# Will this change to a Trainium2 kernel pass its check?

The kernel runs 3 model parts in a row (falcon, hunyuan, whisper) on the 8 cores of one Trainium2 chip. It is written with Tile and Bass and kept as a source tree under src/, which a build step joins into one file. The check builds it, runs it in the instruction-level simulator with the race detector on, and compares the outputs with a reference. The source before the change passes.

## The change

~~~diff
--- a/src/common/exchange.py
+++ b/src/common/exchange.py
@@ -1,23 +1,34 @@
+import itertools
 import concourse.bass as bass
 from concourse.replica_groups import get_cc_xor_peer_info
 from concourse.tile import Entry
 from concourse.libnrt import get_dma_mask_from_physical, logical_to_physical_core_id
 from src.common.types import CORES, GROUP, POOL_, SP_
+_COUNT = itertools.count()
 PAIR_ENTRY = Entry(first=tuple(((core ^ 1, 0),) for core in range(128)), own="first")
 def all_gather(env, dst, src, repeat, sizes=None):
     _broadcast(env, dst, src, repeat=repeat, sizes=sizes)
 def all_to_all(env, dst, src, rearrange, sizes=None):
     _broadcast(env, dst, src, rearrange=rearrange, sizes=sizes)
 def _broadcast(env, dst, src, **how):
-    with env.tc.collective(replica_groups=GROUP, shared_outs=[dst], sems=1) as cc:
-        inc = cc.remote_dma_broadcast_einops(dst, src, remote_sem=cc.sems[0], **how)
-        cc.wait_inc(cc.sems[0], inc, acquire=[dst])
+    nc, tc = env.nc, env.tc
+    arrived, sent = _semaphores(tc)
+    done = {}
+    with tc.tile_critical(done=done):
+        send = nc.gpsimd.remote_dma_broadcast_einops(dst, src, remote_sem=arrived, local_sem=sent, **how)
+        done |= {(arrived, send.ins.remote_sem_inc()): [_whole(dst)], (sent, nc.gpsimd.remote_dma_broadcast_local_sem_inc): [_whole(src)]}
 def swap_with_pair(env, dst, src):
-    with env.tc.collective(replica_groups=GROUP, shared_outs=[dst], sems=1, entry=PAIR_ENTRY) as cc:
-        for arm in env.tc.SwitchCoreId([POOL_], n=128):
+    nc, tc = env.nc, env.tc
+    arrived, sent = _semaphores(tc)
+    with tc.tile_critical(done={(arrived, 16): [_whole(dst)], (sent, 16): [_whole(src)]}):
+        for arm in nc.gpsimd.switch_core_id(n=128):
             to = get_cc_xor_peer_info(arm.logical, 1)
-            cc.remote_dma(dst, src, remote_sem=cc.sems[0], pid=to.peer_pid, routing_id=to.peer_routing_id, dma_engine_mask=to.peer_dma_mask)
-        cc.wait_inc(cc.sems[0], _bits(to.peer_dma_mask), acquire=[dst], expected_ns=3000)
+            nc.gpsimd.remote_dma(dst, src, remote_sem=arrived, local_sem=sent, pid=to.peer_pid, routing_id=to.peer_routing_id, dma_engine_mask=to.peer_dma_mask)
+def _whole(ap):
+    return ap.tensor.ap()
+def _semaphores(tc):
+    count = next(_COUNT)
+    return tc.alloc_semaphore(f"arrived{count}"), tc.alloc_semaphore(f"sent{count}")
 def to_rank0(env, whole, pieces):
     with env.tc.collective(replica_groups=GROUP, shared_outs=[whole], sems=1, alternate_barrier_sems=True) as cc:
         for arm in env.tc.SwitchCoreId([POOL_], n=128):
--- a/src/falcon/attn.py
+++ b/src/falcon/attn.py
@@ -13,7 +13,7 @@
             _unit(env, 2 * n + i, half, mix[:, QT * half : QT * half + QT, i, :])
     mixT = env.tile("f.mixT", [128, 8, 128], BF)
     _transposed(env, n, mix, mixT)
-    mixG = kept[f"f.mixG{n}"] = env.tile("f.mixG", [128, 8, 128], BF)
+    mixG = kept[f"f.mixG{n}"] = env.tile(f"f.mixG{n}", [128, 8, 128], BF)
     all_to_all(env, mixG[:], mixT[:], "R p S f -> S p R f")
 def _unit(env, h, half, mix):
     nc, c = env.nc, env.consts
--- a/src/falcon/mlp.py
+++ b/src/falcon/mlp.py
@@ -37,7 +37,7 @@
                 nc.tensor.matmul(ps[:, who, c], lhsT=hid[:, m, 1 - who, :], rhs=w[m // k][:, m % k, c], start=m == 0 and who == 0, stop=m == C.FT - 1)
     part = env.tile("f.part", [128, width], BF)
     nc.scalar.copy(out=part[:], in_=ps[:, 0, :])
-    got = kept[f"f.got{n}"] = env.tile("f.got", [128, width], BF)
+    got = kept[f"f.got{n}"] = env.tile(f"f.got{n}", [128, width], BF)
     swap_with_pair(env, got[:], part[:])
     nc.vector.tensor_tensor(out=x2[:, side], in0=ps[:, 1, :], in1=x2[:, side], op=ALU.add)
 def finish(env, n):
--- a/src/falcon/plan.py
+++ b/src/falcon/plan.py
@@ -22,14 +22,14 @@
     Buf("f.rec", 32, "f.attn", "f.attn", bufs=2),
     Buf("f.mix", C.TT * 128 * 2, "f.attn", "f.attn", bufs=2),
     Buf("f.mixT", 2048, "f.attn", "f.out", bufs=2),
-    Buf("f.mixG", 2048, "f.attn", "f.out", bufs=2),
+    *(Buf(f"f.mixG{n}", 2048, "f.norm", "f.out") for n in range(2)),
     Buf("f.xo", 4096, "f.attn", "f.out"),
     Buf("f.x2", 8192, "f.out", "h.norm"),
     Buf("f.xn2", 4096, "f.norm2", "f.norm2"),
-    Buf("f.h2T", 2 * 4096, "f.norm2", "f.up"),
+    Buf("f.h2T", 2 * 4096, "f.out", "f.up"),
     Buf("f.hid", C.FT * 256 * 2, "f.up", "h.norm"),
     Buf("f.part", 2048, "f.down", "h.norm", bufs=2),
-    Buf("f.got", 2048, "f.down", "h.norm", bufs=2),
+    *(Buf(f"f.got{n}", 2048 if n == 0 else 1024, "f.norm2", "h.norm") for n in range(3)),
     Buf("f.y0", 4096, "f.down", "h.out"),
 ]
 BANKS = [
--- a/src/hunyuan/mlp.py
+++ b/src/hunyuan/mlp.py
@@ -34,7 +34,7 @@
                 nc.tensor.matmul(ps[:, who, 0:width], lhsT=hid[:, m, 1 - who, :], rhs=w[m // 8][:, m % 8, :], start=m == 0 and who == 0, stop=m == C.FT - 1)
         part = env.tile("h.part", [C.N, width], BF)
         nc.vector.tensor_tensor(out=part[:], in0=ps[:, 0, 0:width], in1=gate[:, c], op=ALU.mult)
-        got = env.tile("h.got", [C.N, width], BF)
+        got = env.tile(f"h.got{i}", [C.N, width], BF)
         swap_with_pair(env, got[:], part[:])
         ff = env.tile("h.ff", [C.N, width], F32)
         nc.vector.tensor_tensor(out=ff[:], in0=ps[:, 1, 0:width], in1=gate[:, c], op=ALU.mult)
--- a/src/hunyuan/plan.py
+++ b/src/hunyuan/plan.py
@@ -16,8 +16,8 @@
     Buf("h.memT", 4096, "f.norm2", "f.norm2"),
     Buf("h.ck", 1024, "f.norm2", "f.up"),
     Buf("h.cv", 712, "f.norm2", "f.up"),
-    Buf("h.ckG", 8192, "f.norm2", "h.cross"),
-    Buf("h.cvG", 8 * 712, "f.norm2", "h.cross"),
+    Buf("h.ckG", 8192, "f.out", "h.cross"),
+    Buf("h.cvG", 8 * 712, "f.out", "h.cross"),
     Buf("h.rms.sq", 1408, "f.norm2", "h.qkv", bufs=2),
     Buf("h.rms.ss", 64, "f.norm2", "h.qkv", bufs=3),
     Buf("h.rms.out", 704, "f.norm2", "h.qkv", bufs=2),
@@ -28,7 +28,7 @@
     Buf("h.ln.mv", 32, "f.down", "h.norm2", bufs=2),
     Buf("h.xn", 2 * C.D, "h.norm", "h.norm2"),
     Buf("h.hT", C.KT * C.N * 2, "h.norm", "h.norm"),
-    Buf("h.hG", 8 * C.KT * C.N * 2, "h.norm", "h.qkv"),
+    Buf("h.hG", 8 * C.KT * C.N * 2, "f.norm2", "h.qkv"),
     *(Buf(f"h.{n}{h}", C.T * 2, "h.norm", "h.attn") for n in "qk" for h in range(C.MINE)),
     Buf("h.v", 8 * C.MINE * (C.HD + 1) * 2, "h.norm", "h.attn"),
     *(Buf(f"h.mz{i}", 3 * C.AUG * 2, "h.norm", "h.attn") for i in range(3)),
@@ -36,7 +36,7 @@
     Buf("h.rec", 32, "h.attn", "h.cross", bufs=2),
     Buf("h.mix", C.QT * C.HD * 2, "h.attn", "h.attn", bufs=2),
     Buf("h.mixT", 8 * C.MINE * C.N * 2, "h.attn", "h.out"),
-    Buf("h.mixG", 8 * C.MINE * C.N * 2, "h.attn", "h.out"),
+    Buf("h.mixG", 8 * C.MINE * C.N * 2, "h.norm", "h.out"),
     Buf("h.x1", 4 * C.D, "h.out", "h.co"),
     Buf("h.x1b", 2 * C.D, "h.out", "h.cq"),
     Buf("h.x1T", C.KT * C.N * 2, "h.out", "h.cq"),
@@ -46,10 +46,10 @@
     Buf("h.cmix", 2 * C.D, "h.cross", "h.co"),
     Buf("h.cmixT", C.KT * C.N * 2, "h.co", "h.co"),
     Buf("h.x2", 4 * C.D, "h.co", "h.end"),
-    Buf("h.h2T", 2 * C.KT * C.N * 2, "h.norm2", "h.up"),
+    Buf("h.h2T", 2 * C.KT * C.N * 2, "h.out", "h.up"),
     Buf("h.hid", C.FT * 2 * C.N * 2, "h.up", "h.down"),
     Buf("h.part", 1024, "h.down", "h.end", bufs=2),
-    Buf("h.got", 1024, "h.down", "h.end", bufs=2),
+    *(Buf(f"h.got{i}", 1024, "h.norm2", "h.end") for i in range(3)),
     Buf("h.ff", 2048, "h.down", "h.end", bufs=2),
     Buf("h.y1", 2 * C.D, "h.down", "h.end"),
 ]
--- a/src/whisper/attn.py
+++ b/src/whisper/attn.py
@@ -13,8 +13,8 @@
     for h in range(count):
         env.nc.tensor.transpose(out=ps[:, h, :], in_=x[:, C.HD * h : C.HD * h + C.HD], identity=env.consts.ident[: C.N, : C.N])
     return ps
-def _gathered(env, mix):
-    mixG = env.tile("w.mixG", [C.N, 8, C.COLS], BF)
+def _gathered(env, mix, which):
+    mixG = env.tile(f"w.mixG{which}", [C.N, 8, C.COLS], BF)
     all_gather(env, mixG[:], mix[:].rearrange("p h d -> p (h d)"), "R p f -> S p R f")
     return mixG
 def operands(env):
@@ -65,7 +65,7 @@
         nc.tensor.matmul(po[:, h, :], lhsT=p[:, h, :], rhs=v[:, h, :], start=True, stop=True)
     mix = env.tile("w.mix", [C.N, C.MINE, C.HD], BF)
     softmax.divide(env, mix[:], po[:], env.tile("w.rec", [128, 4], F32))
-    return _gathered(env, mix)
+    return _gathered(env, mix, 0)
 def cross_attention(env, hT):
     nc, kept = env.nc, env.kept
     ck, cv = kept["w.ck"], kept["w.cv"]
@@ -95,5 +95,5 @@
         for t in range(C.MT):
             nc.tensor.matmul(po[:, h, :], lhsT=p[:, t // 4, C.N * (t % 4) : C.N * (t % 4) + C.N], rhs=cv[:, t, h, :], start=t == 0, stop=t == C.MT - 1)
     softmax.divide(env, mix[:], po[:], env.tile("w.rec", [128, 4], F32))
-    return _gathered(env, mix)
+    return _gathered(env, mix, 1)
 
--- a/src/whisper/out.py
+++ b/src/whisper/out.py
@@ -38,7 +38,7 @@
     accumulate(env, ps[:], pairs)
     y = env.tile("w.y", [C.N, C.PART], BF)
     nc.scalar.copy(out=y[:], in_=ps[:])
-    yG = env.tile("w.yG", [C.N, 8, C.PART], BF)
+    yG = env.tile(f"w.yG{which}", [C.N, 8, C.PART], BF)
     all_gather(env, yG[:], y[:], "R p f -> S p R f")
     nc.vector.tensor_tensor(out=out, in0=x, in1=yG[:].rearrange("p r c -> p (r c)"), op=ALU.add)
 
--- a/src/whisper/plan.py
+++ b/src/whisper/plan.py
@@ -11,8 +11,8 @@
     Buf("w.cv", C.MT * C.MINE * (C.HD + 1) * 2, "f.out", "w.cross"),
     Buf("w.eighth", 32, "f.out", "w.mlp"),
     Buf("w.y", 2 * C.PART, "w.out", "w.out2"),
-    Buf("w.yG", 2 * C.D, "w.out", "w.out2"),
-    Buf("w.x", 2 * C.D, "h.end", "w.out"),
+    *(Buf(f"w.yG{i}", 2 * C.D, "h.out", "w.out2") for i in range(2)),
+    Buf("w.x", 2 * C.D, "h.out", "w.out"),
     Buf("w.ln.stats", 96, "w.self", "w.mlp"),
     Buf("w.ln.mv", 32, "w.self", "w.mlp", bufs=2),
     Buf("w.xn", 2 * C.D, "w.self", "w.mlp"),
@@ -26,7 +26,7 @@
     Buf("w.cp", C.MT * C.N * 2, "w.cross", "w.cross", bufs=3),
     Buf("w.rec", 32, "w.self", "w.cross", bufs=2),
     Buf("w.mix", 2 * C.COLS, "w.self", "w.out2", bufs=2),
-    Buf("w.mixG", 16 * C.COLS, "w.self", "w.out2", bufs=2),
+    *(Buf(f"w.mixG{i}", 16 * C.COLS, "h.out", "w.out2") for i in range(2)),
     Buf("w.mixall", 2 * C.D, "w.out", "w.out2"),
     Buf("w.mixT", C.KT * C.N * 2, "w.out", "w.out2"),
     Buf("w.x1", 4 * C.D, "w.out", "w.out2"),
@@ -34,10 +34,10 @@
     Buf("w.hid", 2 * C.FF_CORE, "w.mlp", "w.mlp"),
     Buf("w.hidT", C.FT * C.N * 2, "w.mlp", "w.mlp"),
     Buf("w.part", 2 * C.D, "w.mlp", "w.end"),
-    Buf("w.parts", 2 * C.D, "w.end", "w.end"),
+    Buf("w.parts", 2 * C.D, "h.out", "w.end"),
     Buf("w.sum", 4 * C.PART, "w.end", "w.end"),
     Buf("w.y2", 2 * C.PART, "w.end", "w.end"),
-    Buf("w.y2G", 2 * C.D, "w.end", "w.end"),
+    Buf("w.y2G", 2 * C.D, "h.out", "w.end"),
 ]
 BANKS = [
     Bank("w.vps", 7),
~~~

## Review

The diff replaces cc collectives by raw remote DMAs inside tile_critical and edits the lifetimes of many Buf entries. Where are the exchange functions called in src/, so that peers' writes can be followed?

~~~text
$ grep -rnE 'Buf\b.*(class|import|=)|class |def tile|def phase|env\.phase|\.enter\(|all_gather|all_to_all|swap_with_pair|to_rank0|tile_critical|PHASES' src
src/main.py:9:def tile_stack_falcon_hunyuan_whisper_kernel(tc, ins, outs):
src/hunyuan/norm.py:1:from src.common.exchange import all_gather
src/hunyuan/norm.py:16:    all_gather(env, hG[:].rearrange("p r k t -> p r (k t)"), hT[:].rearrange("p k t -> p (k t)"), "R p f -> S p R f")
src/hunyuan/mem.py:1:from src.common.exchange import all_gather
src/hunyuan/mem.py:40:    all_gather(env, ckG[:].rearrange("p r h k -> p r (h k)"), ck[:].rearrange("p h k -> p (h k)"), "R p f -> S p R f")
src/hunyuan/mem.py:41:    all_gather(env, cvG[:].rearrange("p r t c -> p r (t c)"), cv[:].rearrange("p t h c -> p (t h c)"), "R p f -> S p R f")
src/hunyuan/mlp.py:1:from src.common.exchange import swap_with_pair
src/hunyuan/mlp.py:38:        swap_with_pair(env, got[:], part[:])
src/hunyuan/attn.py:2:from src.common.exchange import all_to_all
src/hunyuan/attn.py:21:    all_to_all(env, flat(mixG), flat(mixT), "R p S f -> S p R f")
src/hunyuan/plan.py:8:    Buf("h.silu", 64, "f.norm2", "f.norm2", bufs=3),
src/hunyuan/plan.py:15:    Buf("h.mem", 2048, "f.norm2", "f.norm2", bufs=2),
src/hunyuan/plan.py:21:    Buf("h.rms.sq", 1408, "f.norm2", "h.qkv", bufs=2),
src/hunyuan/plan.py:22:    Buf("h.rms.ss", 64, "f.norm2", "h.qkv", bufs=3),
src/hunyuan/plan.py:23:    Buf("h.rms.out", 704, "f.norm2", "h.qkv", bufs=2),
src/hunyuan/plan.py:24:    Buf("h.rms2.sq", C.D, "h.cq", "h.cq", bufs=2),
src/hunyuan/plan.py:25:    Buf("h.rms2.ss", 32, "h.cq", "h.cq", bufs=2),
src/hunyuan/plan.py:26:    Buf("h.rms2.out", C.D // 2, "h.cq", "h.cq", bufs=2),
src/hunyuan/plan.py:27:    Buf("h.ln.stats", 96, "f.down", "h.norm2", bufs=2),
src/hunyuan/plan.py:28:    Buf("h.ln.mv", 32, "f.down", "h.norm2", bufs=2),
src/hunyuan/plan.py:35:    Buf("h.p", 8 * C.T, "h.attn", "h.attn", bufs=3),
src/hunyuan/plan.py:36:    Buf("h.rec", 32, "h.attn", "h.cross", bufs=2),
src/hunyuan/plan.py:37:    Buf("h.mix", C.QT * C.HD * 2, "h.attn", "h.attn", bufs=2),
src/hunyuan/plan.py:45:    Buf("h.cp", 8 * C.N * 2, "h.cross", "h.cross", bufs=4),
src/hunyuan/plan.py:51:    Buf("h.part", 1024, "h.down", "h.end", bufs=2),
src/hunyuan/plan.py:52:    Buf("h.got", 1024, "h.down", "h.end", bufs=2),
src/hunyuan/plan.py:53:    Buf("h.ff", 2048, "h.down", "h.end", bufs=2),
src/hunyuan/mod.py:1:from src.common.exchange import all_gather
src/hunyuan/mod.py:27:    all_gather(env, whole[:, :].rearrange("(p r) f -> p r f", p=1), row[:], "R p f -> S p R f")
src/hunyuan/finish.py:1:from src.common.exchange import store_on_rank0, to_rank0
src/hunyuan/finish.py:6:    to_rank0(env, whole[:, :], lambda rank: [(whole[C.N * rank : C.N * rank + C.N, :], env.kept["h.y1"][:])])
src/hunyuan/out.py:1:from src.common.exchange import swap_with_pair
src/hunyuan/out.py:68:    swap_with_pair(env, h2T[:, 1, :, :], h2T[:, 0, :, :])
src/whisper/mlp.py:1:from src.common.exchange import all_gather, all_to_all
src/whisper/mlp.py:30:    all_to_all(env, parts[:], part[:], "R p S f -> S p R f")
src/whisper/mlp.py:36:    all_gather(env, y2G[:], y2[:], "R p f -> S p R f")
src/whisper/attn.py:2:from src.common.exchange import all_gather
src/whisper/attn.py:18:    all_gather(env, mixG[:], mix[:].rearrange("p h d -> p (h d)"), "R p f -> S p R f")
src/whisper/plan.py:8:    Buf("w.mem", 4 * C.D, "f.out", "h.co", bufs=2),
src/whisper/plan.py:17:    Buf("w.ln.mv", 32, "w.self", "w.mlp", bufs=2),
(87 lines in all)
~~~

It showed eleven calls of the exchange functions, among them src/hunyuan/mod.py:27 (a gather into a tensor named whole) and src/hunyuan/out.py:68 (h2T as both source and destination), but the falcon users were cut off. Which common lines define the exchange, Buf and tile?

~~~text
$ grep -rnE 'all_gather\(|all_to_all\(|swap_with_pair\(|def |class |to_rank0\(|PHASE|"f\.norm"' src/common
src/common/headnorm.py:3:def head_rms(env, name, ps, eps):
src/common/transpose.py:2:def to_columns(env, bank, out, blocks, scale=None, bias=None, on_act=False):
src/common/transpose.py:13:def leave(env, out, ps, scale=None, bias=None, on_act=False):
src/common/arena.py:9:class Buf:
src/common/arena.py:16:class Bank:
src/common/arena.py:21:def pack(bufs, stages, limit=SBUF_BYTES, tries=200):
src/common/arena.py:38:def _place(names, sizes, spans):
src/common/arena.py:48:class Arena:
src/common/arena.py:49:    def __init__(self, tc, stack, bufs, banks, stages):
src/common/arena.py:56:    def tile(self, name, shape, dtype):
src/common/arena.py:60:    def bank(self, name, shape, dtype):
src/common/arena.py:63:def _view(pool, name, shape, dtype, size, bufs, offset):
src/common/arena.py:71:def dtype_size(dtype):
src/common/stream.py:5:def bufs(first, last):
src/common/stream.py:7:class Stream:
src/common/stream.py:8:    def __init__(self, env):
src/common/stream.py:10:    def load(self, src, shape):
src/common/stream.py:14:    def slot(self, shape):
src/common/stream.py:16:    def fill(self, part, src):
src/common/stream.py:18:def rows(w, first, count, cols=None):
src/common/biasrows.py:4:def bufs(first, last):
src/common/biasrows.py:6:class BiasRows:
src/common/biasrows.py:7:    def __init__(self, env):
src/common/biasrows.py:12:    def add(self, key, *sources):
src/common/biasrows.py:22:    def pair(self, key, tokens, columns, scale=None):
src/common/consts.py:6:def bufs(first, last):
src/common/consts.py:15:class Consts:
src/common/consts.py:21:    def eps(self, value):
src/common/consts.py:24:def build(env):
src/common/vectors.py:2:class Columns:
src/common/vectors.py:3:    def __init__(self, env, name):
src/common/vectors.py:5:    def add(self, key, src, width=P):
src/common/vectors.py:12:    def build(self, load=None):
src/common/env.py:4:class Env:
src/common/env.py:14:    def tile(self, name, shape, dtype):
src/common/env.py:16:    def bank(self, name, shape, dtype):
src/common/matmul.py:1:def accumulate(env, out, pairs):
src/common/matmul.py:5:def accumulate_chunks(env, outs, pairs):
src/common/exchange.py:7:def all_gather(env, dst, src, repeat, sizes=None):
src/common/exchange.py:9:def all_to_all(env, dst, src, rearrange, sizes=None):
(63 lines in all)
~~~

The first look showed src/main.py:9 as the kernel entry. Where does it run the stages, and where does it build the environment in which the tiles live?

~~~text
$ cat -n src/main.py | sed -n '1,60p'
1	from contextlib import ExitStack
2	from src import schedule
3	from src.common.env import Env
4	from src.falcon import config as falcon
5	from src.hunyuan import config as hunyuan
6	from src.whisper import config as whisper
7	def input_shard_spec():
8	    return {**falcon.SHARDS, **hunyuan.SHARDS, **whisper.SHARDS}
9	def tile_stack_falcon_hunyuan_whisper_kernel(tc, ins, outs):
10	    with ExitStack() as stack:
11	        env = Env(tc, tc.nc, ins, outs, schedule.arena(tc, stack))
12	        schedule.run(env)
~~~

The second look put Buf, pack and Arena in src/common/arena.py; main.py lines 11 and 12 build Env and call schedule.arena and schedule.run. How does arena.py place a Buf from its first and last stage, and what does _view allocate for its bytes?

~~~text
$ cat -n src/common/arena.py | sed -n '1,75p'
1	import math
2	import random
3	from dataclasses import dataclass
4	import concourse.bass as bass
5	ALIGN = 32
6	BANK = 2048
7	SBUF_BYTES = 212_000
8	@dataclass(frozen=True)
9	class Buf:
10	    name: str
11	    size: int
12	    first: str
13	    last: str
14	    bufs: int = 1
15	@dataclass(frozen=True)
16	class Bank:
17	    name: str
18	    at: int
19	    banks: int = 1
20	    bufs: int = 1
21	def pack(bufs, stages, limit=SBUF_BYTES, tries=200):
22	    order = {s: i for i, s in enumerate(stages)}
23	    spans = {b.name: (order[b.first], order[b.last]) for b in bufs}
24	    sizes = {b.name: -(-b.size // ALIGN) * ALIGN * b.bufs for b in bufs}
25	    best = None
26	    for n in range(tries):
27	        dice = random.Random(n)
28	        weight = {b.name: sizes[b.name] * (1 + (n > 0) * dice.random()) for b in bufs}
29	        whole = {b.name: spans[b.name][1] - spans[b.name][0] >= len(stages) - 1 for b in bufs}
30	        where = _place(sorted(sizes, key=lambda b: (not whole[b], -weight[b], b)), sizes, spans)
31	        peak = max(where[b] + sizes[b] for b in where)
32	        if best is None or peak < best[0]:
33	            best = peak, where
34	        if peak <= limit:
35	            break
36	    assert best[0] <= limit, f"arena: needs {best[0]} bytes of {limit}"
37	    return best[1]
38	def _place(names, sizes, spans):
39	    placed, where = [], {}
40	    for name in names:
41	        (lo, hi), size, at = spans[name], sizes[name], 0
42	        for start, end, first, last in sorted(placed):
43	            if first <= hi and lo <= last and start < at + size and at < end:
44	                at = end
45	        placed.append((at, at + size, lo, hi))
46	        where[name] = at
47	    return where
48	class Arena:
49	    def __init__(self, tc, stack, bufs, banks, stages):
50	        self.bufs = {b.name: b for b in bufs}
51	        self.banks = {b.name: b for b in banks}
52	        assert len(self.bufs) == len(bufs) and len(self.banks) == len(banks), "arena: a name is used twice"
53	        self.where = pack(bufs, stages)
54	        self.sbuf = stack.enter_context(tc.tile_pool(name="arena", bufs=1))
55	        self.psum = stack.enter_context(tc.tile_pool(name="banks", bufs=1, space=bass.MemoryType.PSUM))
56	    def tile(self, name, shape, dtype):
57	        b = self.bufs[name]
58	        size = -(-b.size // ALIGN) * ALIGN
59	        return _view(self.sbuf, name, shape, dtype, size, b.bufs, self.where[name])
60	    def bank(self, name, shape, dtype):
61	        b = self.banks[name]
62	        return _view(self.psum, name, shape, dtype, b.banks * BANK, b.bufs, b.at * BANK)
63	def _view(pool, name, shape, dtype, size, bufs, offset):
64	    count = math.prod(shape[1:])
65	    assert count * dtype_size(dtype) <= size, f"arena: {name} {shape} does not fit {size} bytes"
66	    label = name.replace(".", "_")
67	    flat = pool.tile([128, size // dtype_size(dtype)], dtype, name=label, tag=label, bufs=bufs, offset=offset)
68	    names = "abcd"[: len(shape) - 1]
69	    spread = f"p ({' '.join(names)}) -> p {' '.join(names)}"
70	    return flat[0 : shape[0], 0:count].rearrange(spread, **dict(zip(names, shape[1:])))
71	def dtype_size(dtype):
72	    return 2 if "bfloat16" in str(dtype) else 4
~~~

The file main.py names, src/schedule.py, sets the order of stages. Which functions run, and in which order, so that the first and last stages of the changed Bufs can be compared?

~~~text
$ cat -n src/schedule.py | sed -n '1,75p'
1	from src.common import biasrows, consts, stream
2	from src.common.arena import Arena
3	from src.common.biasrows import BiasRows
4	from src.common.stream import Stream
5	from src.falcon import attn as f_attn
6	from src.falcon import finish as f_finish
7	from src.falcon import mlp as f_mlp
8	from src.falcon import norm as f_norm
9	from src.falcon import out as f_out
10	from src.falcon import plan as f_plan
11	from src.falcon import prepare as f_prepare
12	from src.falcon import qkv as f_qkv
13	from src.hunyuan import attn as h_attn
14	from src.hunyuan import cross as h_cross
15	from src.hunyuan import finish as h_finish
16	from src.hunyuan import mem as h_mem
17	from src.hunyuan import mlp as h_mlp
18	from src.hunyuan import mod as h_mod
19	from src.hunyuan import norm as h_norm
20	from src.hunyuan import out as h_out
21	from src.hunyuan import plan as h_plan
22	from src.hunyuan import prepare as h_prepare
23	from src.hunyuan import qkv as h_qkv
24	from src.whisper import attn as w_attn
25	from src.whisper import layer as w_layer
26	from src.whisper import mem as w_mem
27	from src.whisper import mlp as w_mlp
28	from src.whisper import out as w_out
29	from src.whisper import plan as w_plan
30	from src.whisper import prepare as w_prepare
31	STAGES = [*f_plan.STAGES, *h_plan.STAGES, *w_plan.STAGES]
32	def buffers():
33	    first, last = STAGES[0], STAGES[-1]
34	    shared = [*consts.bufs(first, last), *biasrows.bufs(first, last), *stream.bufs(first, last)]
35	    return [*shared, *f_plan.BUFS, *h_plan.BUFS, *w_plan.BUFS]
36	def arena(tc, stack):
37	    return Arena(tc, stack, buffers(), [*f_plan.BANKS, *h_plan.BANKS, *w_plan.BANKS], STAGES)
38	def run(env):
39	    consts.build(env)
40	    env.stream = Stream(env)
41	    env.rows = BiasRows(env)
42	    f_norm.load(env, [0, 1])
43	    f_prepare.run(env)
44	    f_qkv.load(env, "q")
45	    f_norm.load(env, [2, 3])
46	    f_qkv.load(env, "k")
47	    f_qkv.load(env, "v")
48	    f_norm.run(env, [0, 1])
49	    f_norm.run(env, [2, 3])
50	    f_norm.load(env, [4, 5, 6, 7])
51	    f_prepare.score_operands(env)
52	    f_qkv.queries_keys(env, 0, 0, 256)
53	    f_qkv.queries_keys(env, 0, 256, 256)
54	    f_qkv.values(env, range(0, 4))
55	    f_norm.run(env, [4, 5, 6, 7])
56	    f_prepare.rows(env)
57	    f_out.load(env)
58	    f_qkv.queries_keys(env, 0, 512, 512)
59	    f_qkv.values(env, range(4, 8))
60	    f_attn.pair(env, 0)
61	    f_qkv.queries_keys(env, 1, 0, 512)
62	    f_qkv.queries_keys(env, 1, 512, 512)
63	    f_attn.pair(env, 1)
64	    h_mod.load(env)
65	    h_mem.load(env)
66	    w_prepare.run(env)
67	    w_mem.load(env)
68	    w_mem.begin(env)
69	    w_mem.fetch(env, 0)
70	    f_mlp.load_up(env)
71	    w_mem.piece(env, 0)
72	    f_out.run(env)
73	    f_out.norm(env)
74	    h_prepare.run(env)
75	    h_mod.run(env)
~~~

The diff moves f.mixG, f.got and f.h2T in src/falcon/plan.py. Which other falcon buffers are listed there with their sizes and stages, as neighbours and possible earlier tenants of those bytes?

~~~text
$ cat -n src/falcon/plan.py | sed -n '1,50p'
1	from src.common.arena import Bank, Buf
2	from src.falcon import config as C
3	STAGES = ["f.norm", "f.qkv", "f.attn", "f.out", "f.norm2", "f.up", "f.down", "f.end"]
4	BUFS = [
5	    Buf("f.vrows", 256, "f.norm", "f.norm"),
6	    Buf("f.vcols", 512, "f.norm", "f.down"),
7	    Buf("f.x", 4096, "f.norm", "f.norm", bufs=4),
8	    Buf("f.xn", 4096, "f.norm", "f.norm", bufs=5),
9	    *(Buf(f"f.w{n}", C.KT * C.COLS * 2, "f.norm", "f.attn") for n in "qkv"),
10	    Buf("f.ln.stats", 96, "f.norm", "f.norm2", bufs=2),
11	    Buf("f.ln.mv", 32, "f.norm", "f.norm2", bufs=3),
12	    Buf("f.hT", C.KT * C.T * 2, "f.norm", "f.attn"),
13	    *(Buf(f"f.{n}{h}", C.T * 2, "f.norm", "f.attn") for n in "qk" for h in range(C.HEADS)),
14	    Buf("f.alibi", 2048, "f.norm", "f.norm"),
15	    Buf("f.alibi_part", 3 * 2048, "f.norm", "f.norm"),
16	    Buf("f.slope", 32, "f.norm", "f.norm", bufs=2),
17	    Buf("f.iota", 2048, "f.norm", "f.norm"),
18	    Buf("f.v", C.TT * C.HEADS * (C.HD + 1) * 2, "f.norm", "f.attn"),
19	    *(Buf(f"f.mz{i}", 4 * (C.ROW_MAX + 1) * 2, "f.norm", "f.attn") for i in range(3)),
20	    Buf("f.early", 32, "f.attn", "f.attn", bufs=2),
21	    Buf("f.p", 8 * 1024, "f.attn", "f.attn", bufs=3),
22	    Buf("f.rec", 32, "f.attn", "f.attn", bufs=2),
23	    Buf("f.mix", C.TT * 128 * 2, "f.attn", "f.attn", bufs=2),
24	    Buf("f.mixT", 2048, "f.attn", "f.out", bufs=2),
25	    Buf("f.mixG", 2048, "f.attn", "f.out", bufs=2),
26	    Buf("f.xo", 4096, "f.attn", "f.out"),
27	    Buf("f.x2", 8192, "f.out", "h.norm"),
28	    Buf("f.xn2", 4096, "f.norm2", "f.norm2"),
29	    Buf("f.h2T", 2 * 4096, "f.norm2", "f.up"),
30	    Buf("f.hid", C.FT * 256 * 2, "f.up", "h.norm"),
31	    Buf("f.part", 2048, "f.down", "h.norm", bufs=2),
32	    Buf("f.got", 2048, "f.down", "h.norm", bufs=2),
33	    Buf("f.y0", 4096, "f.down", "h.out"),
34	]
35	BANKS = [
36	    Bank("f.vps", 7),
37	    Bank("f.tr", 0, bufs=2),
38	    Bank("f.mm", 2, bufs=2),
39	    Bank("f.sA", 4, bufs=2),
40	    Bank("f.sC", 6, bufs=2),
41	    Bank("f.pv", 0),
42	    Bank("f.row", 1),
43	    Bank("f.mt", 1),
44	    Bank("f.o", 2, bufs=2),
45	    Bank("f.tr2", 4, bufs=2),
46	    Bank("f.up", 0, bufs=4),
47	    Bank("f.dn0", 0, banks=4),
48	    Bank("f.dn1", 4, banks=2),
49	    Bank("f.dn2", 2, banks=2),
50	]
~~~

arena.py lines 38 to 47 let Bufs share bytes only if their stages do not overlap, and line 36 refuses more than 212000 bytes. Hazards: the peak in f.norm, where f.mixG0 and f.mixG1 are new; peers writing a dst still held by an earlier tenant; counts on arrived. What are the config constants and shared buffers behind these sizes?

~~~text
$ grep -rnE 'falcon/config.py:|^(T|TT|HD|KT|COLS|HEADS|ROW_MAX|FT|QT|MINE|N|D|P|AUG|MT|PART|FF_CORE)\b.*=|Buf\(.*(first, last|f\.norm"|f\.out", "f\.out|f\.out", "w)|^(SLOT|SLOTS|SIZE|COUNT|BYTES|RING|BUFS|KEEP)\w* =' src
src/hunyuan/config.py:1:T = 768
src/hunyuan/config.py:2:N = 96
src/hunyuan/config.py:3:D = 1408
src/hunyuan/config.py:4:KT = D // 128
src/hunyuan/config.py:5:HEADS = 16
src/hunyuan/config.py:6:MINE = 2
src/hunyuan/config.py:7:HD = 88
src/hunyuan/config.py:8:COLS = MINE * HD
src/hunyuan/config.py:10:FF_CORE = FF // 2
src/hunyuan/config.py:11:FT = FF_CORE // 128
src/hunyuan/config.py:17:ROW_MAX = 96
src/hunyuan/config.py:18:AUG = 97
src/hunyuan/config.py:19:QT = T // 128
src/hunyuan/attn.py:8:QT = Q // 128
src/hunyuan/plan.py:4:BUFS = [
src/hunyuan/mod.py:5:PART = C.MOD // 3
src/hunyuan/out.py:10:SLOTS = [(k, min(2, C.KT - k)) for k in range(0, C.KT, 2)]
src/whisper/config.py:1:N = 96
src/whisper/config.py:2:D = 1280
src/whisper/config.py:3:KT = D // 128
src/whisper/config.py:4:MINE = 3
src/whisper/config.py:5:HD = 64
src/whisper/config.py:6:COLS = MINE * HD
src/whisper/config.py:8:MT = MEM // 128
src/whisper/config.py:9:FF_CORE = 5120 // 8
src/whisper/config.py:10:FT = FF_CORE // 128
src/whisper/config.py:13:ROW_MAX = 64
src/whisper/config.py:14:AUG = 65
src/whisper/config.py:16:PART = D // 8
src/whisper/plan.py:4:BUFS = [
src/whisper/plan.py:5:    Buf("w.vrows", 256, "f.out", "f.out"),
src/whisper/plan.py:6:    Buf("w.vcols", 512, "f.out", "w.mlp"),
src/whisper/plan.py:10:    Buf("w.ck", C.MINE * C.MEM * 2, "f.out", "w.cross"),
src/whisper/plan.py:11:    Buf("w.cv", C.MT * C.MINE * (C.HD + 1) * 2, "f.out", "w.cross"),
src/whisper/plan.py:12:    Buf("w.eighth", 32, "f.out", "w.mlp"),
src/common/stream.py:3:SLOT = 8192
src/common/stream.py:4:SLOTS = 8
src/common/stream.py:6:    return [Buf("w.ring", SLOT, first, last, bufs=SLOTS)]
src/common/biasrows.py:5:    return [Buf("c.rows", 2 * WIDTH, first, last)]
src/common/consts.py:8:        Buf("c.ident", 256, first, last),
(73 lines in all)
~~~

schedule.py lines 48 to 73 run f_norm well before f_attn and f_out, and among the changed destinations f.mixG0 and f.mixG1 start in f.norm, f.h2T in f.out. Which tiles does f_norm hold, and does f_norm.run read a Buf whose last stage is f.norm?

~~~text
$ cat -n src/falcon/norm.py | sed -n '1,50p'
1	from src.common.norms import center_scale, mean_rstd
2	from src.common.transpose import to_columns
3	from src.common.types import BF
4	from src.falcon import config as C
5	def load(env, tiles):
6	    for t in tiles:
7	        x = env.tile("f.x", [128, C.D], BF)
8	        env.nc.sync.dma_start(out=x[:], in_=env.ins["falcon_x"][128 * t : 128 * t + 128, :])
9	        env.kept[f"f.x{t}"] = x
10	def run(env, tiles):
11	    if "f.hT" not in env.kept:
12	        env.kept["f.hT"] = env.tile("f.hT", [128, C.KT, C.T], BF)
13	    hT, cols = env.kept["f.hT"], env.kept["f.cols"]
14	    block = []
15	    for t in tiles:
16	        x = env.kept.pop(f"f.x{t}")
17	        mv = mean_rstd(env, "f.ln", x[:], 128, C.D, C.EPS)
18	        xn = env.tile("f.xn", [128, C.D], BF)
19	        center_scale(env, xn[:], x[:], mv, 128)
20	        block.append(xn)
21	    side = slice(128 * tiles[0], 128 * tiles[-1] + 128)
22	    for k in range(C.KT):
23	        to_columns(env, "f.tr", hT[:, k, side], [n[:, 128 * k : 128 * k + 128] for n in block],
24	                   cols["g_a"][:, k : k + 1], cols["b_a"][:, k : k + 1], on_act=k % 4 != 0)
~~~

norm.py lines 7 to 24 show f.x and f.xn used within its load and run, and plan.py gives both the stage f.norm; f.mixG0 now overlaps that stage, so pack must keep the bytes apart. WIDTH stayed unread. For the counts: which lib lines define tile_critical with done, alloc_semaphore, remote_sem_inc and the local increment of the sends?

~~~text
$ grep -rnE 'def tile_critical|def alloc_semaphore|remote_sem_inc\b|remote_dma_broadcast_local_sem_inc|def remote_dma\b|def get_cc_xor_peer_info|def switch_core_id|entry_barrier|def remote_dma_broadcast_einops|def _remote_arriv|peer_dma_mask' lib/concourse
(library or docs, not printed)
~~~

That is answered in part: lib/concourse/tile_rust.pyi:734 and :849 and lib/concourse/bass.py:811 define the calls, and integration.py:427 shows local_sem_inc used as a number per send. What does tile_critical promise about done, its counts, fresh semaphores and remote writes?

~~~text
$ cat -n lib/concourse/tile_rust.pyi | sed -n '849,928p'
(library or docs, not printed)
~~~

The diff now waits for 16 on the pair's semaphore, where the old line used the bits of to.peer_dma_mask. lib/concourse/replica_groups.py:536 and 551 hold the mask. How many engines does that mask name for the peer at core xor 1?

~~~text
$ cat -n lib/concourse/replica_groups.py | sed -n '525,600p'
(library or docs, not printed)
~~~

The hazard of an early peer write turns on which exchange comes first and on what its send depends. The diff names src/falcon/attn.py as the first all_to_all. Which instructions feed mixT, and does f.mixG0 or f.mixG1 come from its own tile in each pair?

~~~text
$ cat -n src/falcon/attn.py | sed -n '1,75p'
1	from src.common import softmax
2	from src.common.exchange import all_to_all
3	from src.common.transpose import leave
4	from src.common.types import ALU, BF, F32
5	from src.falcon import config as C
6	Q = 512
7	QT = Q // 128
8	def pair(env, n):
9	    kept = env.kept
10	    mix = env.tile("f.mix", [128, C.TT, 2, C.HD], BF)
11	    for i in range(2):
12	        for half in range(2):
13	            _unit(env, 2 * n + i, half, mix[:, QT * half : QT * half + QT, i, :])
14	    mixT = env.tile("f.mixT", [128, 8, 128], BF)
15	    _transposed(env, n, mix, mixT)
16	    mixG = kept[f"f.mixG{n}"] = env.tile("f.mixG", [128, 8, 128], BF)
17	    all_to_all(env, mixG[:], mixT[:], "R p S f -> S p R f")
18	def _unit(env, h, half, mix):
19	    nc, c = env.nc, env.consts
20	    q, k, v = env.kept["f.q"][h], env.kept["f.k"][h], env.kept["f.v"]
21	    first = Q * half
22	    mz = env.kept["f.mz"].next()
23	    early = env.tile("f.early", [128, QT], F32)
24	    for i in range(QT):
25	        n = first + 128 * i + 128
26	        for a in range(0, n, 512):
27	            b = min(a + 512, n)
28	            ps = env.bank("f.sA", [128, 512], F32)
29	            nc.tensor.matmul(ps[:, 0 : b - a], lhsT=q[:, n - 128 : n], rhs=k[:, a:b], start=True, stop=b < n)
30	            if b == n:
31	                nc.tensor.matmul(ps[:, b - a - 128 : b - a], lhsT=c.ident[:], rhs=c.mask_qk[:], start=False, stop=True)
32	            last = b == n
33	            softmax.neg_max(env, mz[:, i, C.ROW_MAX : C.ROW_MAX + 1] if last else early[:, i : i + 1], ps[:, 0 : b - a])
34	    if half:
35	        nc.vector.tensor_tensor(out=mz[:, :, C.ROW_MAX], in0=mz[:, :, C.ROW_MAX], in1=early[:], op=ALU.min)
36	    softmax.rows_of(env, "f.row", mz, QT, 128, C.ROW_MAX, q[C.ROW_MAX : C.ROW_MAX + 1, first : first + Q], on_act=True)
37	    tiles = QT * half + QT
38	    p = env.tile("f.p", [128, tiles, Q], BF)
39	    for j in range(tiles):
40	        a = max(128 * j, first) - first
41	        ps = env.bank("f.sC", [128, Q], F32)
42	        diagonal = 128 * j >= first
43	        nc.tensor.matmul(ps[:, a:Q], lhsT=k[:, 128 * j : 128 * j + 128], rhs=q[:, first + a : first + Q], start=True, stop=not diagonal)
44	        if diagonal:
45	            nc.tensor.matmul(ps[:, a : a + 128], lhsT=c.ident[:], rhs=c.mask_kq[:], start=False, stop=True)
46	        softmax.exp(env, p[:, j, a:Q], ps[:, a:Q])
47	    po = env.bank("f.pv", [128, QT, C.HD + 1], F32)
48	    for i in range(QT):
49	        last = QT * half + i
50	        for j in range(last + 1):
51	            nc.tensor.matmul(po[:, i, :], lhsT=p[:, j, 128 * i : 128 * i + 128], rhs=v[:, j, h, :], start=j == 0, stop=j == last)
52	    softmax.divide(env, mix, po[:], env.tile("f.rec", [128, QT], F32))
53	def _transposed(env, n, mix, mixT):
54	    ps = env.bank("f.mt", [128, C.T], BF)
55	    for t in range(C.TT):
56	        env.nc.tensor.transpose(out=ps[:, 128 * t : 128 * t + 128], in_=mix[:, t, :, :].rearrange("p i d -> p (i d)"), identity=env.consts.ident[:])
57	    bias = env.kept["f.cols"]["b_v"][:, n : n + 1]
58	    leave(env, mixT[:, :, 0 : C.NEAR], ps[:, 0 : C.FAR_AT].rearrange("p (s t) -> p s t", s=8), bias=bias, on_act=True)
59	    leave(env, mixT[:, :, C.NEAR : 128], ps[:, C.FAR_AT : C.T].rearrange("p (s t) -> p s t", s=8), bias=bias)
~~~

pair gives each n its own all_to_all from mixT, which depends on mix and the PSUM transposes. replica_groups.py takes the pair mask from the physical ids; get_hbm_peer documents the full 16-bit mask for its same-SE peer. The stub did not show semaphore clearing or the check of done counts, and WIDTH was not read. Does the check bear out that the separate placements suffice?

## Verdict

1. The change drops the cc collectives and their entries from _broadcast and swap_with_pair; to_rank0 keeps its own. Each rewritten exchange now takes its own arrived and sent semaphores in a tile_critical with done; most destinations get an earlier first stage, and f.mixG, f.got, h.got, w.mixG and w.yG a name of their own.
2. Before, the entry of the collective likely held a peer's write until the destination was free. In the rewritten exchanges, placement and earlier exchanges now have to keep such writes apart from earlier tenants.
3. First exchange: norm.py lines 7 to 20 use f.x and f.xn in f.norm. plan.py now starts f.mixG0 and f.mixG1 in f.norm, and arena.py lines 42 to 44 keep overlapping spans apart, so no earlier tenant has those bytes. Closed, and this risk weighs most.
4. f.h2T now starts in f.out, so earlier tenants end by f.attn. A peer in f_out.norm has likely received f.mixG1, whose send in attn.py line 17 follows the attention work. f.got, h.hG, h.mixG and the w tiles follow the same pattern, but their code was not read, so they stay open.
5. Counts: each call takes its own pair of semaphores, so a later exchange cannot meet an earlier wait. The 16 equals the bits of the full mask that get_hbm_peer documents for a same-SE pair; that the pair here is one is likely. Clearing at kernel start was not read: open.
6. Memory: arena.py line 36 limits the peak to 212000 bytes. The two f.mixG add 4096 bytes to f.norm; the full sum was not read, so it is open. The likely outcome is a pass.

Forecast: passes.

## The check

~~~text
tile_stack_falcon_hunyuan_whisper.py: 44 modules, 1763 lines
Relative error of output 0 in the simulator: 4.730e-03
Relative error of output 1 in the simulator: 5.083e-03
Relative error of output 2 in the simulator: 6.748e-03
1 passed
~~~

## What the pass rests on

The check passed, with relative errors of 4.730e-03, 5.083e-03 and 6.748e-03, so separate placements sufficed in that run. Which part they play is still unshown. Does the race detector report a fault once f.mixG0 and f.mixG1 may again be placed on bytes of buffers that end in f.norm, such as f.x and f.xn?

The first stage f.norm of f.mixG0 and f.mixG1 in src/falcon/plan.py keeps the first all_to_all's destination off bytes that f.x, f.xn and other f.norm buffers use. With f.attn instead, arena.py lines 42 to 44 allow shared bytes. Nothing that was read orders a peer's first send after this core's reads in norm.py lines 17 to 24, as the entry barrier is gone, so a fast peer could write there while a slow core still works in f.norm. The kernel should fail with a data race.

~~~diff
--- a/src/falcon/plan.py
+++ b/src/falcon/plan.py
@@ -22,7 +22,7 @@
     Buf("f.rec", 32, "f.attn", "f.attn", bufs=2),
     Buf("f.mix", C.TT * 128 * 2, "f.attn", "f.attn", bufs=2),
     Buf("f.mixT", 2048, "f.attn", "f.out", bufs=2),
-    *(Buf(f"f.mixG{n}", 2048, "f.norm", "f.out") for n in range(2)),
+    *(Buf(f"f.mixG{n}", 2048, "f.attn", "f.out") for n in range(2)),
     Buf("f.xo", 4096, "f.attn", "f.out"),
     Buf("f.x2", 8192, "f.out", "h.norm"),
     Buf("f.xn2", 4096, "f.norm2", "f.norm2"),
~~~

The build should succeed and the race detector should report a RaceCondition between a remote write into f_mixG0 or f_mixG1 and a local access to an f.norm buffer, likely f_x or f_xn.

~~~text
tile_stack_falcon_hunyuan_whisper.py: 44 modules, 1763 lines
E   concourse.bass_interp.WorkerRaceCondition: Worker process crashed during simulation: 1 (exit code 1), 2 (exit code 1), 3 (exit code 1), 4 (exit code 1), 5 (exit code 1), 6 (exit code 1), 7 (exit code 1), 8 (exit code 1)
E   Worker 1 raised bass_rust.RaceCondition: Multi-core race on f_mixG0_1136: prior op issued by core 0, current op issued by core 1 (detected on core 0)
E   WRITE(f_mixG0_1136) without proper synchronization with prior op READ(f_alibi_part_335) that updates DMAHW3_88 to 64, but this WRITE only waited on DMAHW3_88 >= 0. The prior op is SDMA packets on HWDGE queue of Activation (qActDynamicHW) engines 0,1,2,3,4,5,6,7,8,9,10,11,12,13,14,15 (#12 on engine 0).
E   Prior Instruction I-365 : ACT DMACopy wait:S[Pool_88]>=33 out=[dt.bfloat16@f_k0_357_set+68608:[[1024, 1], [64, 16], [1, 64]]] in=[dt.bfloat16@f_alibi_part_335_set+2048:[[3072, 1], [64, 16], [1, 64]]] queue=qActDynamicHW mode=Copy oob_is_err=True cce_op=AluOpType.bypass single_packet=False ant_dge_precooked=False  update:S[DMAHW3_88]+=16 layer=timed_kernel
E   Current Instruction I-1139 :  PL RemoteDMABroadcastHostgenTriggerAnt wait:S[DVE_88]>=125 out=[dt.bfloat16@f_mixG0_1136_set:[[1024, 128], [1, 1024]]] in=[dt.bfloat16@f_mixT_1124_set:[[1024, 128], [1, 1024]]] contiguous_bytes=256 remote_sem=101 remote_sem_name=arrived0 local_sem_update=SyncUpdate(sync_type='semaphore', id=102, ant_name='sent0', update_mode='sem-add-imm', update_value=16, update_reg=None) src_stride_d=256 src_stride_i=262144 src_stride_j=0 dst_stride_s=256 dst_stride_i=262144 dst_stride_j=0 dim_i=128 dim_j=1 dst_shared=False cce=0 cce_dtype=0 replica_group_size=8 port_peer_only=False  layer=timed_kernel
E   Prior READ AP: PhysicalAccessPattern(ap=[[3072, 1], [64, 16], [1, 64]], offset=2048, dtype=dt.bfloat16, dynamic_ap_info=None, memref='f_alibi_part_335', memsetref='f_alibi_part_335_set', shape_register=None, bass_ap=None)
E   Current WRITE AP: PhysicalAccessPattern(ap=[[1024, 128], [1, 128]], offset=128, dtype=dt.bfloat16, dynamic_ap_info=None, memref='f_mixG0_1136', memsetref='f_mixG0_1136_set', shape_register=None, bass_ap=None)
E   Shadow view of prior READ:326
E   Shadow view of current WRITE:879
E   Prior Instruction Traceback:
E     File "test_sim_stack_falcon_hunyuan_whisper.py", line 1161, in test_tile_stack_falcon_hunyuan_whisper
E       _rtest()
E     File "test_sim_stack_falcon_hunyuan_whisper.py", line 867, in test_tile_stack_falcon_hunyuan_whisper
E       _ret = tile_stack_falcon_hunyuan_whisper_kernel(tc, ins, outs)
E     File "src/main.py:12, in tile_stack_falcon_hunyuan_whisper_kernel
E       schedule__run(env)
E     File "src/schedule.py:51, in schedule__run
E       falcon_prepare__score_operands(env)
E     File "src/falcon/prepare.py:48, in falcon_prepare__score_operands
E       nc.scalar.dma_start(out=k[h][falcon_config__ROW_BIAS + i : falcon_config__ROW_BIAS + i + 1, :], in_=part[h : h + 1, i, :])
E   Current Instruction Traceback:
E     File "test_sim_stack_falcon_hunyuan_whisper.py", line 1161, in test_tile_stack_falcon_hunyuan_whisper
E       _rtest()
E     File "test_sim_stack_falcon_hunyuan_whisper.py", line 867, in test_tile_stack_falcon_hunyuan_whisper
E       _ret = tile_stack_falcon_hunyuan_whisper_kernel(tc, ins, outs)
E     File "src/main.py:12, in tile_stack_falcon_hunyuan_whisper_kernel
E       schedule__run(env)
E     File "src/schedule.py:60, in schedule__run
E       falcon_attn__pair(env, 0)
E     File "src/falcon/attn.py:17, in falcon_attn__pair
E       common_exchange__all_to_all(env, mixG[:], mixT[:], "R p S f -> S p R f")
E     File "src/common/exchange.py:12, in common_exchange__all_to_all
E       common_exchange___broadcast(env, dst, src, rearrange=rearrange, sizes=sizes)
E     File "src/common/exchange.py:18, in common_exchange___broadcast
E       send = nc.gpsimd.remote_dma_broadcast_einops(dst, src, remote_sem=arrived, local_sem=sent, **how)
E     File "concourse/bass.py", line 830, in remote_dma_broadcast_einops
E   (The other workers' errors are in this exception's `raised`, and on stderr.)
1 failed
~~~

## Why

In src/falcon/plan.py the changed kernel starts f.mixG0 and f.mixG1 in f.norm, so src/common/arena.py lines 42 to 44 keep them off the bytes of every buffer live in f.norm. That kernel passed. With f.attn as their first stage and nothing else altered, worker 1 raised RaceCondition: core 1's broadcast wrote f_mixG0 on core 0 without proper synchronization with core 0's earlier DMA read of f_alibi_part. The runs do not isolate the other destinations, such as f.h2T or h.hG, or the semaphore counts.

In these versions, f.mixG allowed onto bytes of f.norm buffers failed with the bare broadcast, while the source with tc.collective and a start in f.attn passed, as did the bare broadcast with a start in f.norm.

Read before the verdict: src/main.py:1-60, src/common/arena.py:1-75, src/schedule.py:1-75, src/falcon/plan.py:1-50, src/falcon/norm.py:1-50, lib/concourse/tile_rust.pyi:849-928, lib/concourse/replica_groups.py:525-600, src/falcon/attn.py:1-75.
